# Will this change to a Trainium2 kernel pass its check?

The kernel runs 3 model parts in a row (wan, longf, mobilellm) on the 8 cores of one Trainium2 chip. It is written with Tile and Bass and kept as a source tree under src/, which a build step joins into one file. The check builds it, runs it in the instruction-level simulator with the race detector on, and compares the outputs with a reference. The source before the change passes.

## The change

~~~diff
--- a/src/schedule.py
+++ b/src/schedule.py
@@ -26,13 +26,12 @@
         s.prefetch(2)
         norm.load(kit, s, 1, sync, kit.pid_sp)
         consts.load_halves(kit, s, kit.nc.scalar)
-def next_loads(kit, s):
-    w_bias.load(kit, s)
-    w_bias.load_gains(kit, s)
-    s.prefetch(2)
-    norm.load_rope(kit, s, kit.nc.sync, kit.pid_sp)
-    s.load("load_b", kit.sb["mem"], [(kit.sb["mem"][:], kit.ins["wan_mem"][:, :])])
-    consts.load_pick(kit, s, kit.nc.sync, kit.pid_sp)
+        s.prefetch(2)
+        w_bias.load(kit, s)
+        w_bias.load_gains(kit, s)
+        norm.load_rope(kit, s, sync, kit.pid_sp)
+        s.load("load_b", kit.sb["mem"], [(kit.sb["mem"][:], kit.ins["wan_mem"][:, :])])
+        consts.load_pick(kit, s, sync, kit.pid_sp)
 def late_loads(kit):
     with section(kit, "late loads") as s:
         w_bias.load_late(kit, s, kit.nc.sync)
@@ -41,7 +40,7 @@
     nc = kit.nc
     consts.build(kit)
     begin(kit)
-    norm.measure(kit, lambda s: next_loads(kit, s))
+    norm.measure(kit)
     norm.run(kit)
     norm.rope_tables(kit)
     qkv.queries(kit)
--- a/src/wan/norm.py
+++ b/src/wan/norm.py
@@ -12,7 +12,7 @@
         s.load("load_d", kit.sb[name], half(kit.sb[name], kit.ins[f"wan_{name}"], pid % 2, 0, 4), engine)
 def tile(kit, i):
     return kit.sb[f"x_half{i // 2}"][:, i % 2, :]
-def measure(kit, next_loads):
+def measure(kit):
     nc, sb = kit.nc, kit.sb
     with mod.spread_first(kit):
         with section(kit, "wan modulation a, norm") as s:
@@ -22,9 +22,6 @@
             def look(i):
                 for c in range(3):
                     stats(s, tile(kit, i), st[i], c, 3)
-                    if i == 2 and c == 0:
-                        s.sp.after(dve)
-                        next_loads(s)
                 moments(s, st[i], 3)
                 act.after(dve)
                 rsqrt(s, st[i][:, 20:21], st[i][:, 19:20], "eps6")
~~~

## Review

The change moves the second group of loads from inside norm.measure, behind a wait of the sync engine on dve, to the opening section in src/schedule.py. How does the opening section order its loads, and what does prefetch get called with there?

~~~text
$ cat -n src/schedule.py | sed -n '1,80p'
1	from contextlib import ExitStack
2	from src import landing
3	from src.common import consts
4	from src.common.arena import Arena
5	from src.common.base import BF, POOL, SP, Kit
6	from src.common.exchange import collect, on_rank0
7	from src.common.lines import section
8	from src.common.stream import Stream
9	from src.longf import attend as l_attend, down as l_down, enter as l_enter, output as l_output, plan as l_plan, up as l_up
10	from src.longf import weights as l_weights
11	from src.mobilellm import attend as m_attend, down as m_down, enter as m_enter, output as m_output, plan as m_plan
12	from src.mobilellm import up as m_up, weights as m_weights
13	from src.wan import attention as w_attention, bias as w_bias, cross, cross_output, down, mod, norm, output, plan as w_plan, qkv, up
14	from src.wan import weights as w_weights
15	from src.wan.tokens import own, rows_of
16	FIRST, LAST = w_plan.STAGES[0], m_plan.STAGES[-1]
17	GROUPS_OF_LOADS = ("load_a", "load_c0", "load_x0", "load_x1", "load_b", "load_c", "load_d", "load_e", "load_f", "load_g", "load_h", "load_i", "load_j", "load_k")
18	def join_loads(first, second, third):
19	    at = [load.name for load in second].index("l_down0")
20	    return first + second[:at] + third[:1] + second[at:] + third[1:]
21	def begin(kit):
22	    sync = kit.nc.sync
23	    with section(kit, "loads") as s:
24	        mod.load(kit, s)
25	        norm.load(kit, s, 0, sync, kit.pid_sp)
26	        s.prefetch(2)
27	        norm.load(kit, s, 1, sync, kit.pid_sp)
28	        consts.load_halves(kit, s, kit.nc.scalar)
29	def next_loads(kit, s):
30	    w_bias.load(kit, s)
31	    w_bias.load_gains(kit, s)
32	    s.prefetch(2)
33	    norm.load_rope(kit, s, kit.nc.sync, kit.pid_sp)
34	    s.load("load_b", kit.sb["mem"], [(kit.sb["mem"][:], kit.ins["wan_mem"][:, :])])
35	    consts.load_pick(kit, s, kit.nc.sync, kit.pid_sp)
36	def late_loads(kit):
37	    with section(kit, "late loads") as s:
38	        w_bias.load_late(kit, s, kit.nc.sync)
39	        s.load("load_e", kit.sb["x_own"], own(kit.sb["x_own"], kit.ins["wan_x"], kit.pid_sp))
40	def wan_layer(kit):
41	    nc = kit.nc
42	    consts.build(kit)
43	    begin(kit)
44	    norm.measure(kit, lambda s: next_loads(kit, s))
45	    norm.run(kit)
46	    norm.rope_tables(kit)
47	    qkv.queries(kit)
48	    qkv.keys(kit)
49	    mod.second(kit)
50	    qkv.values(kit)
51	    qkv.turned_keys(kit)
52	    qkv.turned_queries(kit)
53	    late_loads(kit)
54	    w_attention.run(kit)
55	    mod.spread(kit)
56	    with section(kit, "cross gain") as s:
57	        w_bias.load_gain(kit, s)
58	    output.run(kit)
59	    cross.run(kit)
60	    cross_output.run(kit)
61	    with section(kit, "longf loads") as s:
62	        w_bias.load_down(kit, s)
63	        l_enter.load(kit, s, nc.sync)
64	        m_enter.load(kit, s, nc.sync)
65	    up.run(kit)
66	    down.send(kit, 0)
67	    down.keep_own(kit, 0)
68	    l_enter.vectors(kit)
69	    l_enter.hand_over(kit, lambda s: down.ahead(kit, s))
70	    down.send(kit, 1)
71	    return collect_half(kit, 0)
72	def longf_layer(kit, y0_lo):
73	    l_attend.run(kit)
74	    down.keep_own(kit, 1, ("l_qkv",))
75	    y0_hi = collect_half(kit, 1)
76	    l_output.run(kit)
77	    m_enter.tables(kit)
78	    l_up.run(kit)
79	    store_whole(kit, 0, y0_lo, 0)
80	    m_enter.fold_attention(kit)
~~~

The opening section loads mod, then norm part 0, prefetch(2), norm part 1 and the halves on the scalar queue; the second group followed from a callback in norm.measure. What do norm.load, norm.load_rope and measure read, write and wait on?

~~~text
$ cat -n src/wan/norm.py | sed -n '1,80p'
1	from src.common.base import ACT, ALU, EXP_SET
2	from src.common.lines import section
3	from src.common.norms import moments, normalize, rsqrt, stats
4	from src.common.warm import warm
5	from src.wan import config as C, mod
6	from src.wan.tokens import half
7	def load(kit, s, piece, engine, pid):
8	    x = kit.sb[f"x_half{piece}"]
9	    s.load(f"load_x{piece}", x, half(x, kit.ins["wan_x"], pid % 2, 2 * piece, 2), engine)
10	def load_rope(kit, s, engine, pid):
11	    for name in ("cos", "sin"):
12	        s.load("load_d", kit.sb[name], half(kit.sb[name], kit.ins[f"wan_{name}"], pid % 2, 0, 4), engine)
13	def tile(kit, i):
14	    return kit.sb[f"x_half{i // 2}"][:, i % 2, :]
15	def measure(kit, next_loads):
16	    nc, sb = kit.nc, kit.sb
17	    with mod.spread_first(kit):
18	        with section(kit, "wan modulation a, norm") as s:
19	            act, dve = s.act, s.dve
20	            st = [sb["ln_stat"][:, 21 * i:21 * i + 21] for i in range(C.TILES)]
21	            ends = {}
22	            def look(i):
23	                for c in range(3):
24	                    stats(s, tile(kit, i), st[i], c, 3)
25	                    if i == 2 and c == 0:
26	                        s.sp.after(dve)
27	                        next_loads(s)
28	                moments(s, st[i], 3)
29	                act.after(dve)
30	                rsqrt(s, st[i][:, 20:21], st[i][:, 19:20], "eps6")
31	                ends[i] = act.n
32	            def divide(i):
33	                dve.after(act, ends[i])
34	                normalize(s, tile(kit, i), tile(kit, i), st[i][:, 18:19], st[i][:, 20:21])
35	            mod.vectors(kit, s)
36	            nc.scalar.preload_act_table_set(EXP_SET)
37	            warm(kit, s, 2, 8)
38	            look(0)
39	            look(1)
40	            mod.first(kit, s)
41	            divide(0)
42	            divide(1)
43	            s.finish(dve, sb["x_half0"])
44	            look(2)
45	            look(3)
46	            divide(2)
47	            divide(3)
48	            s.finish(dve, sb["x_half1"])
49	            s.finish(act, sb["ln_stat"], sb["eps6"])
50	            s.finish(s.pe, sb["heat"], kit.ps[1])
51	def run(kit):
52	    nc, sb = kit.nc, kit.sb
53	    with section(kit, "wan norm turned") as s:
54	        pe, dve, act = s.pe, s.dve, s.act
55	        turned, emptied = {}, {}
56	        def turn(b, k):
57	            j = 12 * b + k
58	            p = kit.bank16(j % 4)[:, 0:256]
59	            if j >= 4:
60	                pe.after(*emptied[j - 4])
61	            for a in range(2):
62	                last = nc.tensor.transpose(p[:, a * 128:(a + 1) * 128], tile(kit, 2 * b + a)[:, k * 128:(k + 1) * 128], sb["ident"][:])
63	            turned[j] = pe.did(last)
64	        def modulate(b, k):
65	            j = 12 * b + k
66	            p, out = kit.bank16(j % 4)[:, 0:256], sb[f"h_t{b}"][:, k, :]
67	            scale, shift = sb["mod"][:, 12 + k:13 + k], sb["mod"][:, k:k + 1]
68	            line = act if k % 5 in (0, 2) else dve
69	            line.after(pe, turned[j])
70	            if line is dve:
71	                n = dve.did(nc.vector.tensor_scalar(out=out, in0=p, scalar1=scale, scalar2=shift, op0=ALU.mult, op1=ALU.add))
72	            else:
73	                n = act.did(nc.scalar.activation(out, p, ACT.Identity, scale=scale, bias=shift))
74	            emptied[j] = (line, n)
75	            if k >= C.KT - 4:
76	                s.finish(line, sb[f"h_t{b}"])
77	        warm(kit, s, 4, 14)
78	        ready = mod.apply_first(kit, s, kit.bank(7)[:, 0:24])
79	        act.after(dve, ready)
80	        dve.after(dve, ready)
~~~

The opening section is built from section and s.load, whose meaning the lines of src/schedule.py do not show. How does src/common/lines.py order a load, count its semaphore and choose its queue?

~~~text
$ cat -n src/common/lines.py | sed -n '1,80p'
1	from contextlib import contextmanager
2	class Line:
3	    def __init__(self, engine, sem):
4	        self.engine, self.sem, self.n = engine, sem, 0
5	    def did(self, inst, by=1):
6	        inst.then_inc(self.sem, by)
7	        self.n += by
8	        return self.n
9	    def after(self, line, n=None):
10	        self.engine.wait_ge(line.sem, line.n if n is None else n)
11	class Section:
12	    def __init__(self, kit):
13	        nc, sem = kit.nc, kit.sems
14	        self.kit, self.done, self.loaded, self.read, self.groups, self.touched = kit, {}, {}, {}, {}, {}
15	        self.pe, self.dve, self.act = Line(nc.tensor, sem["pe"]), Line(nc.vector, sem["dve"]), Line(nc.scalar, sem["act"])
16	        self.pool, self.sp = Line(nc.gpsimd, sem["pool"]), Line(nc.sync, sem["sp"])
17	    def finish(self, line, *tensors, n=None):
18	        self.done.setdefault((line.sem, line.n if n is None else n), []).extend(t[:] for t in tensors)
19	    def touch(self, line, *banks):
20	        for bank in banks:
21	            self.touched[line.sem, bank // 2] = line.n
22	    def load(self, group, tensor, parts, engine=None, reads=()):
23	        engine = engine or self.kit.nc.sync
24	        sem = self.kit.sems[group]
25	        entry = self.groups.setdefault(group, [sem, 0, []])
26	        for dst, src in parts:
27	            engine.dma_start(out=dst, in_=src).then_inc(sem, 16)
28	            entry[1] += 16
29	        entry[2] += [tensor, *reads]
30	    def weights(self, name, line=None):
31	        stream = self.kit.stream
32	        slot = stream.slot(name)
33	        if slot in self.loaded:
34	            (line or self.pe).engine.wait_ge(stream.sems[slot], self.loaded[slot])
35	        return stream.get(name)
36	    def drop(self, name, line=None, n=None, hold=False):
37	        stream, line = self.kit.stream, line or self.pe
38	        self.read[stream.slot(name)] = (line, line.n if n is None else n)
39	        stream.release(name)
40	        if not hold:
41	            self.refill()
42	    def refill(self, line=None, n=None, upto=None):
43	        stream = self.kit.stream
44	        if line:
45	            self.sp.after(line, n)
46	        while (slot := stream.free(upto)) is not None:
47	            if slot in self.read:
48	                self.sp.after(*self.read[slot])
49	            self.loaded[slot] = stream.issue(self.loaded.get(slot, 0))
50	    def prefetch(self, count):
51	        stream = self.kit.stream
52	        for _ in range(count):
53	            slot = stream.free(None)
54	            self.loaded[slot] = stream.issue()
55	    def keep(self, *names):
56	        stream = self.kit.stream
57	        for name in names:
58	            self.read[stream.slot(name)] = (self.pe, self.pe.n)
59	    def close(self):
60	        stream = self.kit.stream
61	        for slot, (line, n) in self.read.items():
62	            if slot not in self.loaded:
63	                self.finish(line, stream.slots[slot], n=n)
64	        for (sem, pair), n in self.touched.items():
65	            self.done.setdefault((sem, n), []).append(self.kit.ps[pair][:])
66	        for line in (self.pe, self.dve, self.act, self.pool, self.sp):
67	            if line.n:
68	                self.done.setdefault((line.sem, line.n), [])
69	        for sem, n, tensors in self.groups.values():
70	            self.done.setdefault((sem, n), []).extend(t[:] for t in tensors)
71	        for slot, n in self.loaded.items():
72	            self.done.setdefault((stream.sems[slot], n), []).append(stream.slots[slot][:])
73	@contextmanager
74	def section(kit, name):
75	    s = Section(kit)
76	    with kit.tc.tile_critical(name=name, done=s.done):
77	        yield s
78	        s.close()
~~~

The lines of src/schedule.py import Stream and show two s.prefetch(2) uses, but not what a prefetch does. How does src/common/stream.py place a prefetched load, and what does it wait for?

~~~text
$ cat -n src/common/stream.py | sed -n '1,80p'
1	from src.common.arena import RING_SLOTS, SLOT_BYTES
2	class Load:
3	    def __init__(self, name, shape, parts, whole=False):
4	        size = 2
5	        for d in shape:
6	            size *= d
7	        assert size <= SLOT_BYTES, (name, size)
8	        self.name, self.shape, self.parts, self.whole = name, shape, parts, whole
9	PIECE = 512
10	WHOLE = 1537
11	def pieces(dst, src):
12	    n = dst.shape[-1]
13	    parts = -(-n // PIECE)
14	    if parts == 1 or n % parts or n >= WHOLE:
15	        return [(dst, src)]
16	    size = n // parts
17	    at = (slice(None),) * (len(dst.shape) - 1)
18	    return [(dst[(*at, slice(i * size, (i + 1) * size))], src[(*at, slice(i * size, (i + 1) * size))]) for i in range(parts)]
19	def block(name, src, shape, whole=False):
20	    return Load(name, shape, lambda view: [(view, src)], whole)
21	class Stream:
22	    def __init__(self, kit, loads):
23	        self.nc, self.slots, self.loads = kit.nc, kit.sb.ring, loads
24	        self.at = {load.name: i for i, load in enumerate(loads)}
25	        assert len(self.at) == len(loads)
26	        self.issued, self.released = 0, 0
27	        self.sems = [kit.tc.alloc_semaphore(f"slot{i}") for i in range(RING_SLOTS)]
28	    def view(self, i):
29	        load = self.loads[i]
30	        n = 1
31	        for d in load.shape:
32	            n *= d
33	        flat = self.slots[i % RING_SLOTS][:, 0:n]
34	        dims = " ".join(f"d{j}" for j in range(len(load.shape)))
35	        return flat.rearrange(f"p ({dims}) -> p {dims}", **{f"d{j}": d for j, d in enumerate(load.shape)})
36	    def issue(self, count=0):
37	        i = self.issued
38	        load = self.loads[i]
39	        for dst, src in (piece for pair in load.parts(self.view(i)) for piece in ([pair] if load.whole else pieces(*pair))):
40	            self.nc.sync.dma_start(out=dst, in_=src).then_inc(self.sems[i % RING_SLOTS], 16)
41	            count += 16
42	        self.issued += 1
43	        return count
44	    def slot(self, name):
45	        return self.at[name] % RING_SLOTS
46	    def free(self, upto):
47	        ready = self.issued < min(self.at[upto] if upto else len(self.loads), self.released + RING_SLOTS)
48	        return self.issued % RING_SLOTS if ready else None
49	    def release(self, name):
50	        assert self.at[name] == self.released, (name, self.loads[self.released].name)
51	        self.released += 1
52	    def get(self, name):
53	        i = self.at[name]
54	        assert self.released <= i < self.issued, (name, i, self.released, self.issued)
55	        return self.view(i)
~~~

prefetch issues into a free ring slot, counting from zero. Stream.free permits an issue only while issued is below released plus RING_SLOTS, a size the stream lines did not show. Where does src/common/arena.py place the ring and the tiles, and how many slots does it give?

~~~text
$ cat -n src/common/arena.py | sed -n '1,80p'
1	from src.common.base import BF, F32, U8, nbytes
2	ARENA_BYTES = 206 * 1024
3	RING_SLOTS, SLOT_BYTES = 18, 6144
4	PAD = 64
5	FAR = 5
6	def round_up(n):
7	    return (n + PAD - 1) // PAD * PAD
8	def plan(rows, stages, base):
9	    for far in range(FAR, 0, -1):
10	        out = place(rows, stages, base, far)
11	        if not isinstance(out, str):
12	            return out
13	    raise AssertionError(out)
14	def place(rows, stages, base, far):
15	    at = {s: i for i, s in enumerate(stages)}
16	    size_of = lambda r: round_up(nbytes(r[1], r[2]))
17	    life = lambda r: at[r[4]] - at[r[3]] + 1
18	    todo = sorted(rows, key=lambda r: (life(r) < len(stages), -life(r) * size_of(r), r[0]))
19	    placed, out = [], {}
20	    for name, shape, dtype, first, last in todo:
21	        lo, hi, size = at[first], at[last], round_up(nbytes(shape, dtype))
22	        assert lo <= hi and name not in out, name
23	        best = None
24	        for offset in sorted({0, *(o + s for o, s, _, _ in placed), *(o - size for o, _, _, _ in placed)}):
25	            if offset < 0 or offset + size > base:
26	                continue
27	            gap = far
28	            for o, s, a, b in placed:
29	                if o < offset + size and offset < o + s:
30	                    gap = min(gap, a - hi if a > hi else lo - b)
31	            if gap > 0 and (best is None or gap > best[0]):
32	                best = (gap, offset)
33	        if not best:
34	            return f"{name}: no {size} bytes at {first}..{last}"
35	        placed.append((best[1], size, lo, hi))
36	        out[name] = (best[1], shape, dtype)
37	    return out
38	class Arena:
39	    def __init__(self, ctx, nc, rows, groups, stages):
40	        region = ctx.enter_context(nc.sbuf_tensor("arena", [128, ARENA_BYTES], U8))
41	        base = nc.lookup_mloc(region).addr
42	        self.ring = [
43	            nc.alloc_sbuf_tensor_at(f"ring{i}", [128, SLOT_BYTES // 2], BF, offset=base + i * SLOT_BYTES)
44	            for i in range(RING_SLOTS)
45	        ]
46	        at, self.of, named = RING_SLOTS * SLOT_BYTES, {}, {r[0]: r for r in rows}
47	        for group in groups:
48	            size = 0
49	            for name in group:
50	                _, shape, dtype, _, _ = named.pop(name)
51	                self.of[name] = nc.alloc_sbuf_tensor_at(name, list(shape), dtype, offset=base + at)
52	                size = max(size, round_up(nbytes(shape, dtype)))
53	            at += size
54	        for name, (offset, shape, dtype) in plan(list(named.values()), stages, ARENA_BYTES - at).items():
55	            self.of[name] = nc.alloc_sbuf_tensor_at(name, list(shape), dtype, offset=base + at + offset)
56	        self.ps = [ctx.enter_context(nc.psum_tensor(f"ps{i}", [128, 1024], F32)) for i in range(4)]
57	    def __getitem__(self, name):
58	        return self.of[name]
~~~

Section.load adds 16 per transfer to a group semaphore and close publishes the group total. The group list in src/schedule.py names fourteen semaphores, while the lines read use load_x and load_d by name. Where over the whole of src is each group name used?

~~~text
$ grep -rnE '"load_|load_\w+"|f"load' src
src/wan/norm.py:9:    s.load(f"load_x{piece}", x, half(x, kit.ins["wan_x"], pid % 2, 2 * piece, 2), engine)
src/wan/norm.py:12:        s.load("load_d", kit.sb[name], half(kit.sb[name], kit.ins[f"wan_{name}"], pid % 2, 0, 4), engine)
src/wan/bias.py:5:    s.load("load_k", sb["brow_g"], [(sb["brow_g"][row:row + 1, col:col + 384], ins[f"wan_{name}"][:].unsqueeze(0)) for name, (row, col) in GROUPED.items()])
src/wan/bias.py:8:        s.load("load_c", kit.sb[name], [(kit.sb[name][:], kit.ins[f"wan_{src}"][:].partition_broadcast(128))])
src/wan/bias.py:11:    s.load("load_e", sb["brow"], [(sb["brow"][32 * i:32 * i + 1, :], ins[f"wan_{name}"][:].unsqueeze(0)) for i, name in enumerate(WIDE)], engine)
src/wan/bias.py:14:        s.load("load_i", kit.sb[name], [(kit.sb[name][:], kit.ins[f"wan_{src}"][:].partition_broadcast(128))])
src/wan/bias.py:16:    s.load("load_f", kit.sb["b_down"], [(kit.sb["b_down"][:], kit.ins["wan_b_down"][:].partition_broadcast(128))])
src/wan/mod.py:7:    s.load("load_a", sb["cond_row"], [(sb["cond_row"][:], ins["wan_cond"][:, :])], act)
src/wan/mod.py:9:    s.load("load_a", rows, [
src/mobilellm/project.py:67:        s.load("load_j", sb["m_yo"], parts, reads=[sb["m_xt"]])
src/mobilellm/enter.py:7:        s.load("load_h", kit.sb[f"m_{name}"], [(kit.sb[f"m_{name}"][:], kit.ins[f"mobilellm_{name}"][:, :].rearrange("(i p) d -> p i d", p=128))], engine)
src/schedule.py:17:GROUPS_OF_LOADS = ("load_a", "load_c0", "load_x0", "load_x1", "load_b", "load_c", "load_d", "load_e", "load_f", "load_g", "load_h", "load_i", "load_j", "load_k")
src/schedule.py:34:    s.load("load_b", kit.sb["mem"], [(kit.sb["mem"][:], kit.ins["wan_mem"][:, :])])
src/schedule.py:39:        s.load("load_e", kit.sb["x_own"], own(kit.sb["x_own"], kit.ins["wan_x"], kit.pid_sp))
src/common/consts.py:21:    s.load("load_c0", kit.sb["halves"], [(kit.sb["halves"][:], halves[:, :])], engine)
src/common/consts.py:24:    s.load("load_c", kit.sb["pick"], [(kit.sb["pick"][:], table[ds(pid % 2, 1), :, :].rearrange("a r c -> (a r) c"))], engine)
src/longf/enter.py:16:    s.load("load_f", rows, parts, engine)
src/longf/enter.py:17:    s.load("load_f", brow, [(brow[0:1, :], ins["longf_b_o"][:].unsqueeze(0))], engine)
src/longf/enter.py:19:        s.load("load_f", sb[name], [(sb[name][:], ins[f"longf_{src}"][:].partition_broadcast(C.OWN))], engine)
src/longf/enter.py:37:            s.load("load_g", res, [(res[to:to + n, :], y0[frm:frm + n, :]) for to, frm, n in parts], reads=[y0])
~~~

The loads moved write brow_g, the gains, ring slots, cos, sin, mem and pick; arena.place lets tiles whose stage spans do not meet share bytes. Hazards open: shared bytes, lost wait on dve, sync queue order, semaphores. Which stage spans does src/wan/plan.py give these tiles?

~~~text
$ cat -n src/wan/plan.py | sed -n '1,80p'
1	from src.common.base import BF, F32
2	from src.wan.config import D, G, H, HALF, HEADS, HT, KT, TILES
3	STAGES = ["w_mod", "w_ln", "w_qkv", "w_attn", "w_mix", "w_o", "w_cq", "w_cross", "w_co", "w_up", "w_down", "w_out"]
4	BUFFERS = [
5	    ("cond_row", [1, 384], BF, "w_mod", "w_mod"), ("cond", [128, 3], BF, "w_mod", "w_attn"),
6	    ("vec_rows", [93, 128], BF, "w_mod", "w_mod"), ("vecs", [128, 93], F32, "w_mod", "w_up"),
7	    ("mod_a", [128, 12], F32, "w_mod", "w_mod"), ("mod_a_row", [12, 1, 128], F32, "w_mod", "w_ln"), ("mod_a_rows", [96, 1, 128], F32, "w_mod", "w_ln"),
8	    ("mod_b", [128, 24], F32, "w_qkv", "w_qkv"), ("mod_b_row", [12, 2, 128], F32, "w_qkv", "w_attn"), ("mod_b_rows", [96, 2, 128], F32, "w_qkv", "w_attn"),
9	    ("gate_rows", [12, 2, 128], BF, "w_qkv", "w_attn"),
10	    ("mod", [128, 72], F32, "w_mod", "w_co"),
11	    ("mem", [128, D], BF, "w_mod", "w_qkv"), ("mem_t", [128, KT, 128], BF, "w_qkv", "w_qkv"),
12	    ("mk", [128, G], BF, "w_qkv", "w_qkv"), ("memkv", [128, 6, 128], BF, "w_qkv", "w_attn"),
13	    ("memkv_all", [128, 8, 6, 128], BF, "w_qkv", "w_cross"),
14	    ("brow", [128, D], BF, "w_qkv", "l_o"), ("brow_g", [128, 768], BF, "w_mod", "w_qkv"),
15	    ("g_q", [128, G], BF, "w_mod", "w_qkv"), ("g_k", [128, G], BF, "w_mod", "w_qkv"), ("g_ck", [128, G], BF, "w_mod", "w_qkv"),
16	    ("g_cq", [128, D], BF, "w_qkv", "w_cq"),
17	    *((f"x_half{j}", [128, 2, D], BF, "w_mod", "w_ln") for j in range(2)), ("ln_stat", [128, 84], F32, "w_ln", "w_ln"), *((f"h_t{b}", [128, KT, 256], BF, "w_ln", "w_qkv") for b in range(2)),
18	    ("cos", [128, TILES, 64], BF, "w_mod", "w_ln"), ("sin", [128, TILES, 64], BF, "w_mod", "w_ln"),
19	    ("cos2", [128, TILES, 64, 2], BF, "w_ln", "w_qkv"), ("sin2", [128, TILES, 64, 2], BF, "w_ln", "w_qkv"),
20	    ("raw", [128, 2, G], BF, "w_qkv", "w_qkv"), ("rope_a", [128, 2, G], BF, "w_qkv", "w_qkv"), ("rope_b", [128, 2, G], BF, "w_qkv", "w_qkv"),
21	    ("rot", [128, 2, TILES, G], BF, "w_qkv", "w_qkv"), ("square", [128, 512], BF, "w_qkv", "w_cq"),
22	    ("ssq", [128, 9], F32, "w_qkv", "w_qkv"), ("sum_row", [9, 128], F32, "w_qkv", "w_qkv"), ("sum_rows", [72, 128], F32, "w_qkv", "w_qkv"),
23	    ("rstd", [128, 9], F32, "w_qkv", "w_qkv"), ("stat", [128, 64], F32, "w_cross", "w_co"),
24	    ("diag8", [128, 8, 128], BF, "w_qkv", "w_qkv"), ("diag4", [128, 4, 128], BF, "w_cross", "w_cross"), ("diag_m", [128, 128], BF, "w_qkv", "w_qkv"),
25	    *((f"k_{o}{h}", [128, 512], BF, "w_qkv", "w_attn") for h in range(HEADS) for o in ("own", "oth")),
26	    ("v_own", [128, TILES, G], BF, "w_qkv", "w_attn"), ("v_oth", [128, TILES, G], BF, "w_qkv", "w_attn"),
27	    *((f"q_t{h}", [128, 512], BF, "w_qkv", "w_attn") for h in range(HEADS)),
28	    ("prob_wide", [128, 3, 1024], BF, "w_attn", "w_attn"), ("prob_t_wide", [128, 3, 1024], BF, "w_attn", "w_attn"),
29	    ("diag", [128, 3, 2, 128], BF, "w_attn", "m_attn"), ("att_stat", [128, 24], F32, "w_attn", "m_attn"),
30	    *((f"mix{h}", [128, 8, 64], BF, "w_attn", "w_mix") for h in range(3)), *((f"mix_all{h}", [128, 8, 64], BF, "w_attn", "w_o") for h in range(3)),
31	    ("x_own", [128, D], BF, "w_qkv", "w_o"), ("gate2", [128, D], BF, "w_attn", "w_o"), ("gate5", [128, D], BF, "w_attn", "l_o"),
32	    ("x1", [128, D], F32, "w_o", "w_up"), ("b_co", [128, D], BF, "w_attn", "w_o"), ("b_down", [128, D], BF, "w_up", "w_up"), ("x1_b", [128, D], BF, "w_o", "w_o"), *((f"x1_t{c}", [128, 4, 128], BF, "w_o", "w_cq") for c in range(3)),
33	    ("q2", [128, D], BF, "w_cq", "w_cq"), *((f"q2_t{c}", [128, 4, 128], BF, "w_cq", "w_cross") for c in range(3)), ("cq", [128, 4], F32, "w_cq", "w_cross"),
34	    ("p2", [128, H, 256], BF, "w_cross", "w_cross"), ("p2_t", [128, 2 * H, 128], BF, "w_cross", "w_cross"),
35	    *((f"cmix{c}", [128, 4, 128], BF, "w_cross", "w_co") for c in range(3)), ("x2", [128, D], F32, "w_co", "l_o"),
36	    ("x2_h", [128, D], BF, "w_co", "w_co"), *((f"h2{o}{c}", [128, 4, 128], BF, "w_co", "w_up") for c in range(3) for o in ("", "_oth")),
37	    ("hid", [128, HT, 256], BF, "w_up", "l_o"), ("x2g", [128, HALF], F32, "w_down", "l_o"),
38	    *((f"part{i}{o}", [128, HALF], BF, "w_down", "l_o") for i in range(2) for o in ("", "_oth")),
39	    *((f"y0_{h}", [128, HALF], BF, "w_down", "l_up") for h in ("lo", "hi")),
40	]
~~~

The grep showed load_c0 for halves and load_c for pick, each in one line of src/common/consts.py. What does consts.build write ahead of the loads, and which shared constants does the file list?

~~~text
$ cat -n src/common/consts.py | sed -n '1,70p'
1	import numpy as np
2	from src.common.base import ALU, BF, F32, ds
3	from src.common.lines import section
4	ROWS = [
5	    ("ident", [128, 128], BF), ("ident_f", [128, 128], F32), ("ones_sq", [128, 128], BF),
6	    ("eps6", [128, 1], F32), ("eps5", [128, 1], F32), ("pick", [72, 9], F32), ("halves", [96, 24], F32), ("heat", [128, 512], BF), ("lower", [128, 128], BF), ("upper", [128, 128], BF),
7	]
8	NEG = -(2.0 ** 100)
9	def pick_table():
10	    out = np.zeros((2, 8, 9, 9), np.float32)
11	    for t in range(2):
12	        out[t, t::2] = np.eye(9)
13	    return out.reshape(2, 72, 9)
14	def halves_table():
15	    out = np.zeros((8, 12, 2, 12), np.float32)
16	    for r in range(8):
17	        out[r, :, r % 2, :] = np.eye(12)
18	    return out.reshape(96, 24)
19	def load_halves(kit, s, engine):
20	    halves = kit.nc.inline_tensor(halves_table())
21	    s.load("load_c0", kit.sb["halves"], [(kit.sb["halves"][:], halves[:, :])], engine)
22	def load_pick(kit, s, engine, pid):
23	    table = kit.nc.inline_tensor(pick_table())
24	    s.load("load_c", kit.sb["pick"], [(kit.sb["pick"][:], table[ds(pid % 2, 1), :, :].rearrange("a r c -> (a r) c"))], engine)
25	def build(kit):
26	    nc, sb = kit.nc, kit.sb
27	    with section(kit, "constants") as s:
28	        fills = (("heat", 0.5), ("ident", 1.0), ("ident_f", 1.0), ("lower", 0.0), ("upper", 0.0), ("ones_sq", 1.0), ("eps6", 1e-6), ("eps5", 1e-5))
29	        filled = {name: s.dve.did(nc.vector.memset(sb[name][:], value)) for name, value in fills}
30	        for name, op, sign, fill in (
31	            ("ident", ALU.is_equal, 1, 0.0), ("ident_f", ALU.is_equal, 1, 0.0), ("lower", ALU.is_ge, 1, NEG), ("upper", ALU.is_ge, -1, NEG),
32	        ):
33	            s.pool.after(s.dve, filled[name])
34	            done = s.pool.did(nc.gpsimd.affine_select(
35	                out=sb[name][:], in_=sb[name][:], pattern=[[-sign, 128]], compare_op=op, fill=fill, base=0, channel_multiplier=sign))
36	            s.finish(s.pool, sb[name], n=done)
37	        for name in ("ones_sq", "heat", "eps6", "eps5"):
38	            s.finish(s.dve, sb[name], n=filled[name])
~~~

src/schedule.py imports Arena, which takes rows, groups and stages, but its first lines did not show it built. Where does the rest of src/schedule.py set up semaphores, tile groups and the order of the kernel?

~~~text
$ cat -n src/schedule.py | sed -n '80,150p'
80	    m_enter.fold_attention(kit)
81	    with m_enter.spread(kit):
82	        l_down.run(kit)
83	    return y0_hi
84	def mobilellm_layer(kit, y0_hi):
85	    nc, sb = kit.nc, kit.sb
86	    y1 = nc.dram_tensor("y1_whole", list(kit.outs[1].shape), BF)
87	    with collect(kit, [y1[:, :]], lambda r: [(0, l_down.rows_of(y1, sb["y1"], r))]):
88	        pass
89	    m_attend.run(kit)
90	    store_whole(kit, 0, y0_hi, y0_hi.shape[1])
91	    m_output.run(kit)
92	    m_up.run(kit)
93	    store_whole(kit, 1, y1)
94	    m_down.run(kit)
95	    on_rank0(kit, lambda engine: m_down.store(engine, kit))
96	def collect_half(kit, half):
97	    own = kit.sb["y0_hi" if half else "y0_lo"]
98	    whole = kit.nc.dram_tensor(f"y0_whole{half}", [kit.outs[0].shape[0], own.shape[1]], BF)
99	    with collect(kit, [whole[:, :]], lambda r: [(0, rows_of(whole, own, r))]):
100	        pass
101	    return whole
102	def store_whole(kit, i, whole, first=0):
103	    out = kit.outs[i][:, first:first + whole.shape[1]]
104	    on_rank0(kit, lambda engine: engine.dma_start(out=out, in_=whole[:, :]))
105	def run(tc, ins, outs):
106	    kit = Kit(tc, ins, outs)
107	    nc = kit.nc
108	    with ExitStack() as ctx:
109	        rows = [(*r, FIRST, LAST) for r in consts.ROWS] + w_plan.BUFFERS + l_plan.BUFFERS + m_plan.BUFFERS
110	        kit.sb = Arena(ctx, nc, rows, landing.GROUPS, w_plan.STAGES + l_plan.STAGES + m_plan.STAGES)
111	        kit.ps = kit.sb.ps
112	        kit.sems = {name: tc.alloc_semaphore(name) for name in ("pe", "dve", "act", "pool", "sp", *GROUPS_OF_LOADS)}
113	        kit.pid_sp = nc.sync.partition_id()
114	        kit.stream = Stream(kit, join_loads(w_weights.loads(kit), l_weights.loads(kit), m_weights.loads(kit)))
115	        with tc.manual_schedule(engines={POOL, SP}):
116	            y0_lo = wan_layer(kit)
117	            y0_hi = longf_layer(kit, y0_lo)
118	            mobilellm_layer(kit, y0_hi)
~~~

brow_g, the gains, mem, cos and sin are live from w_mod on, and pick from FIRST to LAST, so place gives them no bytes of tiles live then. Arena groups escape that rule: which names does src/landing.py group, and is a newly early tile there?

~~~text
$ grep -rnE . src/landing.py
1:GROUPS = (
2:    ("memkv_all", "l_x", "y2_all0"),
3:    ("k_oth0", "l_mix_all", "m_yt", "y2_all1"), ("k_oth1",), ("k_oth2",),
4:    ("v_oth", "m_mix_a_all", "y2_all2"),
5:    ("mod_a_rows",), ("sum_rows",), ("mod_b_rows", "m_r_all"),
6:    ("mix_all0", "h2_oth0", "part0_oth", "m_mix_b_all", "y2_all3"), ("mix_all1", "h2_oth1", "part1_oth", "m_xr"), ("mix_all2", "h2_oth2", "m_part_oth"),
7:)
~~~

src/landing.py groups mod_a_rows alone; none of brow_g, g_q, g_k, g_ck, mem, cos, sin, pick stands in its printed lines. Which lines over the whole of src call next_loads, norm.measure, or touch mem, cos, sin, pick, brow_g and the three gains?

~~~text
$ grep -rnE 'next_loads|measure\(|"mem"\]|"cos"|"sin"|"pick"\]|"brow_g"|"g_q"|"g_k"|"g_ck"|sb\[f"g_|bias_row\(' src
src/wan/norm.py:11:    for name in ("cos", "sin"):
src/wan/norm.py:15:def measure(kit, next_loads):
src/wan/norm.py:27:                        next_loads(s)
src/wan/norm.py:95:            s.dve.did(nc.vector.tensor_copy(sb["cos2"][:, :, :, a], sb["cos"][:]))
src/wan/norm.py:96:            s.dve.did(nc.vector.tensor_scalar(out=sb["sin2"][:, :, :, a], in0=sb["sin"][:], scalar1=-1.0 if a == 0 else 1.0, scalar2=None, op0=ALU.mult))
src/wan/norm.py:97:        s.finish(s.dve, sb["cos"], sb["sin"], sb["cos2"], sb["sin2"])
src/wan/bias.py:5:    s.load("load_k", sb["brow_g"], [(sb["brow_g"][row:row + 1, col:col + 384], ins[f"wan_{name}"][:].unsqueeze(0)) for name, (row, col) in GROUPED.items()])
src/wan/bias.py:7:    for name, src in (("g_q", "g_qn"), ("g_k", "g_kn"), ("g_ck", "g_ckn")):
src/wan/bias.py:17:def bias_row(kit, psum, name, lo=0, n=384):
src/wan/bias.py:20:        rhs = kit.sb["brow_g"][row:row + 1, col + lo:col + lo + n]
src/wan/plan.py:14:    ("brow", [128, D], BF, "w_qkv", "l_o"), ("brow_g", [128, 768], BF, "w_mod", "w_qkv"),
src/wan/plan.py:15:    ("g_q", [128, G], BF, "w_mod", "w_qkv"), ("g_k", [128, G], BF, "w_mod", "w_qkv"), ("g_ck", [128, G], BF, "w_mod", "w_qkv"),
src/wan/plan.py:18:    ("cos", [128, TILES, 64], BF, "w_mod", "w_ln"), ("sin", [128, TILES, 64], BF, "w_mod", "w_ln"),
src/wan/wide.py:13:        bias_row(kit, kit.bank(c), f"b_{name}", c * 512, 512)
src/wan/memkv.py:6:    bias_row(kit, psum, f"b_{name}")
src/wan/memkv.py:19:            last = nc.tensor.transpose(p[:, j * 128:(j + 1) * 128], sb["mem"][:, k * 128:(k + 1) * 128], sb["ident"][:])
src/wan/memkv.py:22:    s.finish(s.pe, sb["mem"])
src/wan/memkv.py:33:    s.dve.did(nc.vector.tensor_tensor(out=sb["mk"][:], in0=psum, in1=sb["g_ck"][:], op=ALU.mult))
src/wan/memkv.py:34:    s.finish(s.dve, sb["mk"], sb["g_ck"], kit.ps[3])
src/wan/qkv.py:11:        bias_row(kit, psum, f"b_{name}")
src/wan/qkv.py:50:    s.finish(s.pe, sb["h_t0"], sb["h_t1"], sb["ones_sq"], sb["brow_g"])
src/wan/qkv.py:55:        rotated(kit, s, "q", QUERIES, "g_q")
src/wan/qkv.py:60:            rotated(kit, s, "k", KEYS, "g_k")
src/wan/qkv.py:83:        s.finish(s.pe, sb["h_t0"], sb["h_t1"], sb["ones_sq"], sb["brow_g"], sb["mem_t"])
src/wan/qkv.py:104:            s.pe.did(nc.tensor.matmul(psum, lhsT=sb["sum_rows"][:], rhs=sb["pick"][:], start=True, stop=True))
src/wan/qkv.py:113:            s.finish(s.pe, sb["rot"], sb["sum_rows"], sb["pick"], sb["ident"])
src/mobilellm/enter.py:6:    for name in ("cos", "sin"):
src/schedule.py:29:def next_loads(kit, s):
src/schedule.py:34:    s.load("load_b", kit.sb["mem"], [(kit.sb["mem"][:], kit.ins["wan_mem"][:, :])])
src/schedule.py:44:    norm.measure(kit, lambda s: next_loads(kit, s))
src/common/consts.py:24:    s.load("load_c", kit.sb["pick"], [(kit.sb["pick"][:], table[ds(pid % 2, 1), :, :].rearrange("a r c -> (a r) c"))], engine)
~~~

The first 80 lines of src/wan/norm.py showed norm.run reading no weights and ending in a ready count. How does the rest refill the ring on sync after the move, and in which section do rope_tables read cos and sin?

~~~text
$ cat -n src/wan/norm.py | sed -n '78,110p'
78	        ready = mod.apply_first(kit, s, kit.bank(7)[:, 0:24])
79	        act.after(dve, ready)
80	        dve.after(dve, ready)
81	        s.refill(dve, ready, "w_cq1")
82	        for k in range(3):
83	            turn(0, k)
84	        for j in range(24):
85	            modulate(j // 12, j % 12)
86	            if j + 3 < 24:
87	                turn((j + 3) // 12, (j + 3) % 12)
88	        s.finish(pe, sb["x_half0"], sb["x_half1"], sb["ident"], sb["halves"], sb["mod_a_rows"], sb["heat"], kit.ps[2])
89	        s.finish(dve, sb["mod"], sb["vecs"], kit.ps[0], kit.ps[1], kit.ps[3])
90	        s.finish(act, kit.ps[1], kit.ps[0])
91	def rope_tables(kit):
92	    nc, sb = kit.nc, kit.sb
93	    with section(kit, "wan rotary tables") as s:
94	        for a in range(2):
95	            s.dve.did(nc.vector.tensor_copy(sb["cos2"][:, :, :, a], sb["cos"][:]))
96	            s.dve.did(nc.vector.tensor_scalar(out=sb["sin2"][:, :, :, a], in0=sb["sin"][:], scalar1=-1.0 if a == 0 else 1.0, scalar2=None, op0=ALU.mult))
97	        s.finish(s.dve, sb["cos"], sb["sin"], sb["cos2"], sb["sin2"])
~~~

norm.run refills on sync after a dve wait of its own, so it does not need the deleted wait. No line read decides SP register use, which stays open.

## Verdict

1. The change moves the second loads from norm.measure into section "loads" and deletes the sync wait on dve. Destinations and groups stay.
2. Shared bytes: plan.py lines 11 to 18 start mem, brow_g, g_q, g_k, g_ck, cos and sin at w_mod; schedule.py line 109 gives pick FIRST to LAST. arena.py lines 28 to 32 then keep tiles live at w_mod apart. landing.py groups none of them. consts.py line 28 does not fill them. Closed.
3. Lost wait: no earlier writer or reader of those bytes appeared, so the wait only delayed transfers. norm.py line 81 has its own dve wait. Closed.
4. Ring: stream.py line 47 allows issue below released plus 18 (arena.py line 3); issued goes 2 to 4 with released 0. Slots 2 and 3 each have their own semaphore. Closed.
5. Counts: load_b, load_c, load_d and load_k are used in these loads alone by the grep, and lines.py lines 69 to 72 publish the totals in the done map that line 76 hands to tile_critical. Readers stand in later sections. Closed.
6. Order: the opening loads contain no wait, so sync cannot block on measure. Closed.
7. Open: SP registers for more pid addresses in one body. The kernel likely passes.

Forecast: passes.

## The check

~~~text
tile_stack_wan_longf_mobilellm.py: 50 modules, 2381 lines
Relative error of output 0 in the simulator: 2.555e-03
Relative error of output 1 in the simulator: 4.860e-03
Relative error of output 2 in the simulator: 6.216e-03
1 passed
~~~

## What the pass rests on

The verdict run passed with errors of at most 6.216e-03, so the open register doubt did not fire. The change now leans on private bytes for tiles loaded beside vec_rows. Where in lib is RaceCondition raised?

~~~text
$ grep -rnE 'RaceCondition|potentially conflicting' lib/concourse
(library or docs, not printed)
~~~

What do docs say of the race detector?

~~~text
$ grep -rnE '[Rr]ace detector|detect_race|RaceCondition|race detection' docs
(library or docs, not printed)
~~~

Does the changed kernel survive when cos, now loaded beside vec_rows, takes the bytes of vec_rows?

The choice of separate bytes for tiles loaded in section "loads" is what the change needs: nothing orders the act queue, which fills vec_rows in mod.load, with the sync queue, which fills cos in norm.load_rope. With both placed at the offset of sum_rows, which is used from w_qkv on, their transfers overlap inside one body. The old sync wait on dve came after mod.vectors had read vec_rows. The kernel should fail with a data race.

~~~diff
--- a/src/landing.py
+++ b/src/landing.py
@@ -2,7 +2,7 @@
     ("memkv_all", "l_x", "y2_all0"),
     ("k_oth0", "l_mix_all", "m_yt", "y2_all1"), ("k_oth1",), ("k_oth2",),
     ("v_oth", "m_mix_a_all", "y2_all2"),
-    ("mod_a_rows",), ("sum_rows",), ("mod_b_rows", "m_r_all"),
+    ("mod_a_rows",), ("sum_rows", "cos", "vec_rows"), ("mod_b_rows", "m_r_all"),
     ("mix_all0", "h2_oth0", "part0_oth", "m_mix_b_all", "y2_all3"), ("mix_all1", "h2_oth1", "part1_oth", "m_xr"), ("mix_all2", "h2_oth2", "m_part_oth"),
 )
 
~~~

Data race: the race detector should raise RaceCondition on the bytes shared by vec_rows and cos, between the transfers on the act queue and those on the sync queue, likely on every core.

~~~text
tile_stack_wan_longf_mobilellm.py: 50 modules, 2381 lines
E   concourse.bass_interp.WorkerRaceCondition: Worker process crashed during simulation: 1 (exit code 1), 2 (exit code 1), 3 (exit code 1), 4 (exit code 1), 5 (exit code 1), 6 (exit code 1), 7 (exit code 1), 8 (exit code 1)
E   Worker 1 raised bass_rust.RaceCondition: Single-core race (core 0)
E   WRITE(timed_kernel/cos_126) without proper synchronization with prior op WRITE(timed_kernel/vec_rows_127) that updates load_a to 32, but this WRITE only waited on load_a >= 0. Both are SDMA packets (numbered per (queue, engine) ring, over the whole run, in the order their producers registered them): prior is packets on HWDGE queue of Activation (qActDynamicHW) engines 0,1,2,3,4,5,6,7,8,9,10,11 (#1 on engine 0); current is packets on HWDGE queue of SP (qSPDynamicHW) engines 0,1,2,3,4,5,6,7,8,9,10,11,12,13,14,15 (#27 on engine 0): different DMA queues, and nothing but a waited semaphore orders packets across queues. Remedy: wait the earlier DMA's semaphore before issuing the later one.
E   Prior Instruction I-333 : ACT DMACopy out=[dt.bfloat16@timed_kernel/vec_rows_127_set:[[128, 72], [1, 128]]] in=[dt.bfloat16@wan_b_mod_set:[[128, 72], [1, 128]]] queue=qActDynamicHW mode=Copy oob_is_err=True cce_op=AluOpType.bypass single_packet=False ant_dge_precooked=True  update:S[load_a]+=16 layer=timed_kernel
E   Current Instruction I-366 :  SP DMACopy out=[dt.bfloat16@timed_kernel/cos_126_set:[[256, 32], [64, 4], [1, 64]], R64[SP_bcreg0_lo:SP_bcreg0_hi]] in=[dt.bfloat16@wan_cos_set:R[SP_tmp_12657][[64, 32], [8192, 4], [1, 64]], R64[SP_bcreg0_lo:SP_bcreg0_hi]] queue=qSPDynamicHW mode=Copy oob_is_err=True cce_op=AluOpType.bypass single_packet=False ant_dge_precooked=True  update:S[load_d]+=16 layer=timed_kernel
E   Prior WRITE AP: PhysicalAccessPattern(ap=[[128, 72], [1, 128]], offset=0, dtype=dt.bfloat16, dynamic_ap_info=None, memref='timed_kernel/vec_rows_127', memsetref='timed_kernel/vec_rows_127_set', shape_register=None, bass_ap=None)
E   Current WRITE AP: PhysicalAccessPattern(ap=[[256, 32], [64, 4], [1, 64]], offset=0, dtype=dt.bfloat16, dynamic_ap_info=None, memref='timed_kernel/cos_126', memsetref='timed_kernel/cos_126_set', shape_register=None, bass_ap=None)
E   Shadow view of prior WRITE:8
E   Shadow view of current WRITE:57
E   Prior Instruction Traceback:
E     File "test_sim_stack_wan_longf_mobilellm.py", line 1161, in test_tile_stack_wan_longf_mobilellm
E       _rtest()
E     File "test_sim_stack_wan_longf_mobilellm.py", line 867, in test_tile_stack_wan_longf_mobilellm
E       _ret = tile_stack_wan_longf_mobilellm_kernel(tc, ins, outs)
E     File "src/main.py:7, in tile_stack_wan_longf_mobilellm_kernel
E       schedule__run(tc, ins, outs)
E     File "src/schedule.py:115, in schedule__run
E       y0_lo = schedule__wan_layer(kit)
E     File "src/schedule.py:42, in schedule__wan_layer
E       schedule__begin(kit)
E     File "src/schedule.py:24, in schedule__begin
E       wan_mod__load(kit, s)
E     File "src/wan/mod.py:9, in wan_mod__load
E       s.load("load_a", rows, [
E     File "src/common/lines.py:27, in load
E       engine.dma_start(out=dst, in_=src).then_inc(sem, 16)
E   Current Instruction Traceback:
E     File "test_sim_stack_wan_longf_mobilellm.py", line 1161, in test_tile_stack_wan_longf_mobilellm
E       _rtest()
E     File "test_sim_stack_wan_longf_mobilellm.py", line 867, in test_tile_stack_wan_longf_mobilellm
E       _ret = tile_stack_wan_longf_mobilellm_kernel(tc, ins, outs)
E     File "src/main.py:7, in tile_stack_wan_longf_mobilellm_kernel
E       schedule__run(tc, ins, outs)
E     File "src/schedule.py:115, in schedule__run
E       y0_lo = schedule__wan_layer(kit)
E     File "src/schedule.py:42, in schedule__wan_layer
E       schedule__begin(kit)
E     File "src/schedule.py:32, in schedule__begin
E       wan_norm__load_rope(kit, s, sync, kit.pid_sp)
E     File "src/wan/norm.py:12, in wan_norm__load_rope
...
E     File "src/common/lines.py:27, in load
E       engine.dma_start(out=dst, in_=src).then_inc(sem, 16)
E   caused by RuntimeError: in instruction I-366: OpDebugInfo(OpDebugInfoData { op_name: None, tensorizer_id: None, filename: Some("tile_stack_wan_longf_mobilellm.py"), lineno: Some(209), bass_funcname: Some("common_lines__Section.load"), kernel_name: Some("test_tile_stack_wan_longf_mobilellm:timed_kernel"), 
E   (The other workers' errors are in this exception's `raised`, and on stderr.)
1 failed
~~~

## Why

In the version that passed, section "loads" fills vec_rows from the act queue (load_a) and cos from the sync queue (load_d), with no wait between them. src/wan/plan.py starts both tiles at w_mod, and place in src/common/arena.py gives no overlapping bytes to tiles whose stages overlap, so the two transfers touch different memory. Putting both into the sum_rows group of src/landing.py made the run fail with RaceCondition: the write of cos was not synchronized with that of vec_rows. The run bears out separate bytes for this pair alone; the other moved loads were not isolated, and the shared placement was not run with the old dve wait.

In these runs, cos and vec_rows loaded from two queues with no wait between held with separate bytes and raced with shared ones.

Read before the verdict: src/schedule.py:1-80, src/wan/norm.py:1-80, src/common/lines.py:1-80, src/common/stream.py:1-80, src/common/arena.py:1-80, src/wan/plan.py:1-80, src/common/consts.py:1-70, src/schedule.py:80-150, src/wan/norm.py:78-110.
